# Will this change to a Trainium2 kernel pass its check?

The kernel runs 4 model parts in a row (aimv2, gmlpb, mamba370, rnnt) on the 8 cores of one Trainium2 chip. It is written with Tile and Bass and kept as a source tree under src/, which a build step joins into one file. The check builds it, runs it in the instruction-level simulator with the race detector on, and compares the outputs with a reference. The source before the change passes.

## The change

~~~diff
--- a/src/aimv2/attention.py
+++ b/src/aimv2/attention.py
@@ -9,7 +9,7 @@
 from src.common.lanes import Steps
 from src.common.pe import warm
 from src.common.section import behind, finished, section
-from src.gmlpb.position import pad, permute
+from src.gmlpb.position import Turn, pad, permute
 WEIGHTS = {1: "k", 2: "q", 5: "v"}
 FRONT = ("SQ0", "SQ1", "RT0", "SC0", "RT1", "T0", "SC1", "T1", "D0", "SQ2", "Wk", "D1", "RT2", "SC2", "k0a", "SQ3", "T2", "Wq", "RT3", "Ek0a",
          "D2", "q0a", "SC3", "SQ5", "T3", "Eq0a", "SQ4", "D3", "RT4", "SQ6", "SC4", "k0b", "SC5", "Ek0b", "T4", "SQ7", "q0b", "SQ8", "D4",
@@ -76,9 +76,13 @@
         s.need(nc.gpsimd, "SC9")
         own = own_rows(k, own_lane, pid)
         run(BACK)
-        warm(k, k.bank[0], 12)
+        turn = Turn(k)
+        turn.tiles(k.bank[0:4], 4)
+        warm(k, k.bank[4], 12)
+        turned = [turn.copy(*at) for at in ((nc.vector, k.dve), (nc.scalar, k.act)) * 2]
         s.need(nc.gpsimd, "V9", "q2")
         permute(k, range(4))
+        finished(k, "wposT", *turned[2:])
         finished(k, "send1a", s.at["PD1"])
         finished(k, "send1b", s.at["PD2"])
         finished(k, "recv2", (k.pool, padded))
--- a/src/aimv2/dense.py
+++ b/src/aimv2/dense.py
@@ -23,7 +23,7 @@
         k.stream.issue("wpg")
         ready = [own.last_turn(k.bank[6])]
         own.root()
-        turn.tiles(k.bank[4:6])
+        turn.tiles(k.bank[4:6], 0)
         for lane, c in ready:
             lane.hold(nc.tensor, c)
         gate_up.ahead(k, 0, (k.bank[0], k.bank[1]))
@@ -47,17 +47,14 @@
         nc.scalar.preload_act_table_set(LN_EXP)
         k.act(nc.scalar.activation(k["hf"][:], k["hdt"][:, 1, :], ACT.Exp))
         copied[0].hold(nc.tensor, copied[1])
-        k.dve.hold(nc.tensor, ready)
+        k.dve.hold(nc.tensor, ready[-2])
         halves = [(k.bank[b], slice(256 * i, 256 * i + 256)) for i, b in enumerate((0, 4))]
-        counts = [first_sums(k, 0, bank, cols=cols) for bank, cols in halves]
-        turn.tiles([k.bank[b] for b in (5, 7, 3, 6)])
+        counts = [first_sums(k, 0, bank, cols=cols, late=(gate_up.GROUPS[-1][0], ready[-1])) for bank, cols in halves]
         sums = gate_up.later(k, 0, (k.bank[1], k.bank[2]))
         ready = dense_in.norm_in(k, [lambda i=i, h=h: first_out(k, 0, *h, counts[i]) for i, h in enumerate(halves)], k.bank[4])
         k.stream.issue("down11")
         nc.scalar.preload_act_table_set(GELU)
         left = gate_up.later_out(k, 0, (k.bank[1], k.bank[2]), sums)
-        for engine, lane in ((nc.scalar, k.act), (nc.scalar, k.act), (nc.vector, k.dve), (nc.vector, k.dve)):
-            copied = turn.copy(engine, lane)
         k.io[0].hold(nc.tensor, rows)
         k.io[0].hold(nc.vector, rows)
         done = dense_in.second_half(k, ready, [k.bank[b] for b in (0, 4, 1)], left)
@@ -68,11 +65,10 @@
         finished(k, "gvn", (k.dve, send))
         nc.scalar.preload_act_table_set(GELU)
         banks = [k.bank[b] for b in (3, 6, 7, 5)]
-        copied[0].hold(nc.tensor, copied[1])
         k.act.hold(nc.tensor, done[0])
         counts = dense_in.first_half(k, banks)
         k.act.hold(nc.tensor, done[2])
-        turn.tiles(k.bank[0:2])
+        turn.tiles(k.bank[0:2], 2)
         sums = gate_up.later(k, 1, (k.bank[2], k.bank[4]))
         order_positions(k)
         dense_in.gelu_first(k, counts, banks)
--- a/src/aimv2/down.py
+++ b/src/aimv2/down.py
@@ -1,9 +1,11 @@
 from src.common.dims import ABC, ALU, D
 from src.common.section import finished
 TILES = 22
-def first_sums(k, n, bank, lo=0, hi=TILES, cols=slice(0, 512)):
+def first_sums(k, n, bank, lo=0, hi=TILES, cols=slice(0, 512), late=(TILES, 0)):
     nc = k.nc
     for f in range(lo, hi):
+        if f == late[0]:
+            k.dve.hold(nc.tensor, late[1])
         k.stream.ready(nc.tensor, f"down{n}{f // 8}")
         last = nc.tensor.matmul(bank[0:ABC, cols], k["hid"][:, f, 0:ABC], k[f"down{n}{f // 8}"][:, f % 8, cols], start=f == 0, stop=f == TILES - 1)
     return k.pe(last)
--- a/src/aimv2/gate_up.py
+++ b/src/aimv2/gate_up.py
@@ -66,5 +66,5 @@
         sg_read[g] = dve(nc.vector.tensor_tensor(hid[:, f0:f0 + cnt, 0:width], sg, view[1], ALU.mult))
         banks.give((act, c), (dve, sg_read[g]))
         behind(g)
-    return dve.n
+    return [sg_read[g] for g in range(len(GROUPS))]
 
--- a/src/gmlpb/dense_out.py
+++ b/src/gmlpb/dense_out.py
@@ -11,12 +11,13 @@
         gate = k["uT"][:].rearrange("p (c q) t -> p q c t", q=2)
         k.stream.ready(nc.tensor, "wout0", "wout1")
         for q in range(2):
-            if q:
-                dve.hold(nc.sync, c)
-                k.stream.issue("rin1")
-            c = dve(nc.vector.tensor_tensor(prod[:, 8 * q:8 * q + 8], k[f"recv3_{q}"][:], gate[:, q], ALU.mult))
-            dve.hold(nc.tensor, c)
             for core in range(8):
+                if core % 4 == 0:
+                    half = slice(core, core + 4)
+                    dve.hold(nc.tensor, dve(nc.vector.tensor_tensor(prod[:, 8 * q + core:8 * q + core + 4], k[f"recv3_{q}"][:, half], gate[:, q, half], ALU.mult)))
+                    if q == core == 0:
+                        dve.hold(nc.sync)
+                        k.stream.issue("rin1")
                 u = 2 * core + q
                 nc.tensor.matmul(k.bank[5][0:ABC, :], prod[:, 8 * q + core, :], k[f"wout{u // 8}"][:, u % 8, :], start=u == 0, stop=False)
         row = slice(96, 97)
--- a/src/gmlpb/position.py
+++ b/src/gmlpb/position.py
@@ -14,15 +14,14 @@
             k.stream.release(name, k.pool, c)
 class Turn:
     def __init__(self, k):
-        self.k, self.done, self.open = k, 0, []
-    def tiles(self, banks):
+        self.k, self.open = k, []
+    def tiles(self, banks, first):
         k = self.k
-        for bank in banks:
-            ps, t = bank[:].bitcast(BF16)[0:ABC, 0:768].rearrange("p (c t) -> p c t", c=8), self.done
+        for t, bank in enumerate(banks, first):
+            ps = bank[:].bitcast(BF16)[0:ABC, 0:768].rearrange("p (c t) -> p c t", c=8)
             for c in range(8):
                 last = k.nc.tensor.transpose(ps[:, c], k[f"wpp{t}"][:, c, :], k["ident"][0:ABC, 0:ABC])
             self.open.append((t, ps, k.pe(last)))
-            self.done += 1
     def copy(self, engine, lane):
         k = self.k
         t, ps, count = self.open.pop(0)
~~~

## Review

The diff moves the transposes of wpp4 to wpp7, which fill wposT, from dense.py into attention.py, splits the gate_up wait and reorders dense_out. This look starts at the hunk in attention.py: what stands ahead of and behind the new turn.tiles on banks 0 to 3, and which waits does the tensor engine already have there?

~~~text
$ cat -n src/aimv2/attention.py | sed -n '1,80p'
1	from src.aimv2.attend import Attend
2	from src.aimv2.config import TILES
3	from src.aimv2.loads import gain, own_rows, qkv_weight, x_tile
4	from src.aimv2.norm import Norm
5	from src.aimv2.qkv import Heads
6	from src.aimv2.scores import Scores
7	from src.common import consts, vectors
8	from src.common.dims import LN_EXP
9	from src.common.lanes import Steps
10	from src.common.pe import warm
11	from src.common.section import behind, finished, section
12	from src.gmlpb.position import pad, permute
13	WEIGHTS = {1: "k", 2: "q", 5: "v"}
14	FRONT = ("SQ0", "SQ1", "RT0", "SC0", "RT1", "T0", "SC1", "T1", "D0", "SQ2", "Wk", "D1", "RT2", "SC2", "k0a", "SQ3", "T2", "Wq", "RT3", "Ek0a",
15	         "D2", "q0a", "SC3", "SQ5", "T3", "Eq0a", "SQ4", "D3", "RT4", "SQ6", "SC4", "k0b", "SC5", "Ek0b", "T4", "SQ7", "q0b", "SQ8", "D4",
16	         "T5", "Eq0b", "RT6", "M0_0", "SC6", "V0", "D5", "SC7", "T6", "M1_0", "R0_0", "D6", "SQ9", "V1", "T7", "RT8", "M2_0", "R1_0", "V2",
17	         "D7", "SC8", "M3_0", "R2_0", "SC9", "T8", "R3_0", "k1", "D8", "Ek1", "T9", "D9", "M0_1", "R0_1", "V3", "M1_1", "R1_1", "EV0", "V4",
18	         "M2_1", "R2_1", "V5", "M3_1", "R3_1", "k2", "Ek2", "V6", "M0_2", "R0_2", "M1_2", "R1_2", "V7", "M2_2", "R2_2", "M3_2", "R3_2",
19	         "EV1", "q1", "CL0", "CP0", "Eq1")
20	BACK = ("S0_0", "CN0", "S0_1", "B0_0", "B0_1", "M4_0", "X0_0", "R4_0", "V8", "X0_1", "M5_0", "R5_0", "V9", "S0_2", "EV2", "B0_2", "M6_0",
21	        "X0_2", "R6_0", "P0_0", "S0_3", "M7_0", "B0_3", "R7_0", "P0_1", "X0_3", "M4_1", "R4_1", "S0_4", "B0_4", "M5_1", "R5_1", "X0_4",
22	        "P0_2", "M6_1", "R6_1", "P0_3", "M7_1", "R7_1", "P0_4", "M4_2", "R4_2", "M5_2", "R5_2", "q2", "Eq2", "M6_2", "R6_2", "M7_2", "R7_2",
23	        "S1_0", "S1_1", "CL1", "M8_0", "CP1", "CN1", "NA0", "R8_0", "PL0", "B1_0", "PD0", "B1_1", "X1_0", "M9_0", "R9_0", "X1_1", "S1_2",
24	        "B1_2", "M8_1", "R8_1", "P1_0", "X1_2", "M9_1", "R9_1", "P1_1", "S1_3", "B1_3", "M8_2", "R8_2", "X1_3", "P1_2", "M9_2", "R9_2",
25	        "CL2", "S1_4", "B1_4", "P1_3", "CP2", "X1_4", "CN2", "S2_0", "P1_4", "B2_0", "X2_0", "NA1", "S2_1", "B2_1", "X2_1", "S2_2", "B2_2",
26	        "PL1", "X2_2", "PD1", "P2_0", "S2_3", "B2_3", "P2_1", "X2_3", "S2_4", "B2_4", "P2_2", "X2_4", "P2_3", "P2_4", "NA2", "PL2", "PD2")
27	def attention(k):
28	    nc = k.nc
29	    with section(k, "aimv2_attention"):
30	        s = Steps(k)
31	        norm, heads, scores = Norm(k, s), Heads(k, s), Scores(k, s, (6, 7))
32	        attend = Attend(k, s, scores)
33	        nc.scalar.preload_act_table_set(LN_EXP)
34	        ready = consts.first(k)
35	        ga, w, own_lane, vector_lane = k.io[TILES], dict(zip("kqv", k.io[TILES + 1:TILES + 4])), k.io[TILES + 4], k.io[TILES + 5]
36	        for i in range(TILES):
37	            x_tile(k, i)
38	            if i == 0:
39	                gain(k, ga)
40	            if i in WEIGHTS:
41	                qkv_weight(k, WEIGHTS[i], w[WEIGHTS[i]])
42	        k.stream.issue("up4")
43	        k.pool.hold(nc.tensor, ready)
44	        k.pool.hold(nc.scalar, ready)
45	        k.pool.hold(nc.vector, ready)
46	        warm(k, k.bank[7], 8)
47	        ga.hold(nc.gpsimd)
48	        s.mark("ga", k.pool, nc.gpsimd.tensor_copy(k["ga"][:], k["garows"][:]))
49	        heads.scale("v", w["v"], nc.gpsimd, k.pool)
50	        steps = {"SQ": norm.square, "RT": norm.root, "SC": norm.scale, "T": norm.turn, "D": norm.drain, "V": heads.values, "EV": heads.values_out,
51	                 "M": scores.rows, "R": scores.reduce, "CL": scores.close, "CP": scores.spread, "CN": scores.spread_out,
52	                 "S": attend.score, "B": attend.bias, "X": attend.weights, "P": attend.product, "NA": attend.normalize, "PL": attend.turn, "PD": attend.place}
53	        def run(names):
54	            for name in names:
55	                if name[0] == "W":
56	                    heads.scale(name[1], w[name[1]], nc.vector, k.dve)
57	                elif name[0] in "kq":
58	                    heads.project(name)
59	                elif name[0:2] in ("Ek", "Eq"):
60	                    heads.project_out(name[1:])
61	                else:
62	                    kind = name.rstrip("0123456789_")
63	                    steps[kind](*[int(n) for n in name[len(kind):].split("_")])
64	        pid = nc.gpsimd.partition_id()
65	        rows = vectors.load(k, vector_lane, pid)
66	        run(FRONT)
67	        s.need(nc.gpsimd, "SQ7")
68	        k.pool.hold(nc.gpsimd)
69	        k.pool(nc.gpsimd.memset(k["v"][:, :, 128:129], 1.0))
70	        k.pool.hold(nc.tensor)
71	        consts.rest(k)
72	        k.pool.hold(nc.gpsimd)
73	        padded = pad(k, nc.gpsimd, k.pool, "recv2")
74	        k.pool.hold(nc.gpsimd)
75	        permute(k, range(4, 8))
76	        s.need(nc.gpsimd, "SC9")
77	        own = own_rows(k, own_lane, pid)
78	        run(BACK)
79	        warm(k, k.bank[0], 12)
80	        s.need(nc.gpsimd, "V9", "q2")
~~~

Line 75 calls permute(k, range(4, 8)) ahead of run(BACK) at line 78, and warm at line 79 uses k.bank[0]; these lines show no wait of the tensor engine on that permute. This look opens position.py from the diff: which engine writes the wpp tiles, and does permute or Turn make the tensor engine wait for them?

~~~text
$ cat -n src/gmlpb/position.py | sed -n '1,60p'
1	from src.common.dims import A, AB, ABC, BF16
2	def pad(k, engine, lane, name):
3	    return lane(engine.memset(k[name][ABC:128], 0.0))
4	def permute(k, tiles):
5	    g = k.nc.gpsimd
6	    for t in tiles:
7	        name = f"wp{t // 4}"
8	        k.stream.ready(g, name)
9	        src, out = k[name][:, t % 4, :], k[f"wpp{t}"]
10	        g.tensor_copy(out[:, :, 0:A].rearrange("p c (i j) -> p c i j", i=10), src[:, 0:480].rearrange("p (i c j) -> p c i j", i=10, c=8))
11	        g.tensor_copy(out[:, :, A:AB], src[:, 480:512].rearrange("p (c r) -> p c r", c=8))
12	        c = k.pool(g.tensor_copy(out[:, :, AB:ABC], src[:, 512:768].rearrange("p (c r) -> p c r", c=8)))
13	        if t % 4 == 3:
14	            k.stream.release(name, k.pool, c)
15	class Turn:
16	    def __init__(self, k):
17	        self.k, self.done, self.open = k, 0, []
18	    def tiles(self, banks):
19	        k = self.k
20	        for bank in banks:
21	            ps, t = bank[:].bitcast(BF16)[0:ABC, 0:768].rearrange("p (c t) -> p c t", c=8), self.done
22	            for c in range(8):
23	                last = k.nc.tensor.transpose(ps[:, c], k[f"wpp{t}"][:, c, :], k["ident"][0:ABC, 0:ABC])
24	            self.open.append((t, ps, k.pe(last)))
25	            self.done += 1
26	    def copy(self, engine, lane):
27	        k = self.k
28	        t, ps, count = self.open.pop(0)
29	        k.pe.hold(engine, count)
30	        copy = engine.copy if engine is k.nc.scalar else engine.tensor_copy
31	        return lane, lane(copy(k["wposT"][0:ABC, :, ABC * t:ABC * t + ABC], ps))
~~~

The GpSimd engine writes the wpp tiles in lines 10 to 12; permute returns no count and neither it nor Turn.tiles holds the tensor engine. The diff names wposT, wpp and finished. This look takes these names through src/: where are the tiles placed, and which lines touch wposT or wpp?

~~~text
$ grep -rnE 'wpos|wpp|"wp0"|"wp1"|def finished|def section|def behind|def warm|Turn\(|permute\(|turn\.(tiles|copy)' src
src/aimv2/dense.py:15:        own, turn = Own(k), Turn(k)
src/aimv2/dense.py:26:        turn.tiles(k.bank[4:6])
src/aimv2/dense.py:35:            copied = turn.copy(nc.scalar, k.act)
src/aimv2/dense.py:36:        def behind(g):
src/aimv2/dense.py:39:                pad(k, nc.vector, k.dve, "wposT")
src/aimv2/dense.py:53:        turn.tiles([k.bank[b] for b in (5, 7, 3, 6)])
src/aimv2/dense.py:60:            copied = turn.copy(engine, lane)
src/aimv2/dense.py:75:        turn.tiles(k.bank[0:2])
src/aimv2/dense.py:81:            turned = turn.copy(nc.vector, k.dve)
src/aimv2/dense.py:84:        finished(k, "wposT", turned)
src/aimv2/attention.py:75:        permute(k, range(4, 8))
src/aimv2/attention.py:81:        permute(k, range(4))
src/common/section.py:3:def section(k, name):
src/common/section.py:18:def finished(k, names, *at):
src/common/section.py:21:def behind(k):
src/common/pe.py:37:def warm(k, bank, n, columns=512):
src/gmlpb/plan.py:7:    **{f"wpp{i}": (WPP[i], [ABC, CORES, ABC], BF16) for i in range(8)},
src/gmlpb/plan.py:9:    "wposT": (W + 20480, [128, CORES, T], BF16),
src/gmlpb/position.py:4:def permute(k, tiles):
src/gmlpb/position.py:9:        src, out = k[name][:, t % 4, :], k[f"wpp{t}"]
src/gmlpb/position.py:23:                last = k.nc.tensor.transpose(ps[:, c], k[f"wpp{t}"][:, c, :], k["ident"][0:ABC, 0:ABC])
src/gmlpb/position.py:31:        return lane, lane(copy(k["wposT"][0:ABC, :, ABC * t:ABC * t + ABC], ps))
src/gmlpb/spatial.py:10:        recv, wposT, one = k["recv2"], k["wposT"], k["ones"]
src/gmlpb/spatial.py:18:                    mm = nc.tensor.matmul(ps[0:ABC, 0:384], recv[:, c, TILE * q:TILE * q + TILE], wposT[:, c, 384 * th:384 * th + 384], start=c == 0, stop=False)
src/mamba370/link.py:15:def behind(k, s):
~~~

The grep places wposT at W + 20480 and wpp at WPP in src/gmlpb/plan.py lines 7 and 9, and lists the Turn, permute and copy sites. This look opens that plan: what is WPP, and where does wposT start among the other names in this file?

~~~text
$ cat -n src/gmlpb/plan.py | sed -n '1,40p'
1	from src.common.arena import EXTRA, RECV
2	from src.common.arena import WORK as W
3	from src.common.dims import ABC, BF16, CORES, F32
4	from src.gmlpb.config import DIM, HALF, T
5	WPP = [W + 12352, W + 13888, W + 16640, W + 18176, *(EXTRA + 1536 * i for i in range(4))]
6	PLAN = {
7	    **{f"wpp{i}": (WPP[i], [ABC, CORES, ABC], BF16) for i in range(8)},
8	    "y1": (W + 15552, [ABC, DIM], BF16),
9	    "wposT": (W + 20480, [128, CORES, T], BF16),
10	    "gs": (W + 41728, [ABC, HALF], BF16),
11	    "bs": (W + 44800, [ABC, HALF], BF16),
12	    "brow": (W + 47872, [128, HALF], BF16),
13	    "gxn": (W + 50976, [ABC, DIM], BF16),
14	    "ghT": (W + 52000, [128, 4, ABC], BF16),
15	    "gstats": (W + 52768, [ABC, 32], F32),
16	    "gv": (W + 52896, [ABC, HALF], BF16),
17	    "send3_0": (W + 52896, [ABC, CORES, ABC], BF16),
18	    "send3_1": (W + 54432, [ABC, CORES, ABC], BF16),
19	    "prod": (W + 55968, [ABC, 16, ABC], BF16),
20	    "gvn": (W + 59040, [ABC, HALF], BF16),
21	    "uT": (W + 62112, [ABC, 16, ABC], BF16),
22	    "recv2": (RECV + 2560, [128, CORES, 192], BF16),
23	    "recv3_0": (RECV + 5632, [ABC, CORES, ABC], BF16),
24	    "recv3_1": (RECV + 7168, [ABC, CORES, ABC], BF16),
25	}
~~~

The plan shows wposT at W + 20480, which early writes may now share with an attention tile. This look asks over src/aimv2: where are the byte offsets of the attention tiles set, and which plan entries lie near wposT?

~~~text
$ grep -rnE '^ +\**\{?"[A-Za-z0-9_{}]+": \(|^ +\*\*\{f"|^[A-Z_, ]+ = .*[0-9]{3,}|import .*\bW\b|^W\b|\bWPP\b' src/aimv2
src/aimv2/config.py:2:T, DIM, SCALE = 1280, 1024, 0.088388348
src/aimv2/config.py:4:CHUNKS = {"0a": (0, 256), "0b": (256, 256), "1": (512, 512), "2": (1024, 256)}
src/aimv2/config.py:5:BLOCKS = [(0, 512), (512, 512), (1024, 256)]
src/aimv2/config.py:7:CLASSES = [(0, 0, 480, "send1a", 0, 8, 0, A), (0, 480, 32, "send1a", 0, 8, A, B), (1, 0, 256, "send1a", 0, 8, AB, C),
src/aimv2/plan.py:3:from src.common.arena import WORK as W
src/aimv2/plan.py:7:    "hT": (W, [128, 8, T], BF16),
src/aimv2/plan.py:8:    "wqkv": (W + 20480, [128, 3, 8, 128], BF16),
src/aimv2/plan.py:9:    "qT": (W + 26624, [128, T], BF16),
src/aimv2/plan.py:10:    "kT": (W + 29184, [128, T], BF16),
src/aimv2/plan.py:11:    "v": (W + 31744, [128, 10, 132], BF16),
src/aimv2/plan.py:12:    "garows": (W + 34400, [128, 8], BF16),
src/aimv2/plan.py:13:    "ga": (W + 34400 + 256, [128, 8], F32),
src/aimv2/plan.py:14:    "stats1": (W + 34688, [128, 2, 16], F32),
src/aimv2/plan.py:15:    "junk": (W + 34816, [128, DIM], BF16),
src/aimv2/plan.py:16:    "squares": (W + 31744, [128, DIM], BF16),
src/aimv2/plan.py:17:    **{f"xn{i}": (W + 36864 + 2048 * i, [128, DIM], BF16) for i in range(XN)},
src/aimv2/plan.py:18:    **{f"xt{i}": (W + 45056 + 2048 * i, [128, DIM], BF16) for i in range(TILES)},
src/aimv2/plan.py:19:    **{f"pT{i}": (W + 38912 + 1024 * i, [128, 512], BF16) for i in range(PT)},
src/aimv2/plan.py:20:    "diag": (W + 47104, [128, 4, 128], BF16),
src/aimv2/plan.py:21:    "nmb0": (W + 48128, [128, 512], BF16),
src/aimv2/plan.py:22:    "nmb1": (W + 49152, [128, 512], BF16),
src/aimv2/plan.py:23:    "mixn": (W + 50176, [128, 4, 128], BF16),
src/aimv2/plan.py:24:    "send1a": (RECV + 14848, [128, 8, ABC], BF16),
src/aimv2/plan.py:25:    "send1b": (EXTRA + 6144, [128, 8, D], BF16),
src/aimv2/plan.py:26:    "mx": (CONST + 5216, [128, 10, 4], F32),
src/aimv2/plan.py:27:    "nm": (CONST + 5376, [128, 10], F32),
src/aimv2/plan.py:28:    "rinv": (CONST + 5440, [128, 12], F32),
src/aimv2/plan.py:29:    "recv1a": (RECV, [128, 8, ABC], BF16),
src/aimv2/plan.py:30:    "recv1b": (RECV + 1536, [128, 8, D], BF16),
src/aimv2/plan.py:31:    "x1_0": (W, [ABC, DIM], F32),
src/aimv2/plan.py:32:    "x1_1": (W + 4096, [128, 512], F32),
src/aimv2/plan.py:33:    "h2_0": (W + 6144, [ABC, DIM], BF16),
src/aimv2/plan.py:34:    "h2_1": (W + 8192, [128, 512], BF16),
src/aimv2/plan.py:35:    "h2T": (W + 9216, [128, 8, OWN], BF16),
src/aimv2/plan.py:36:    "y0_0": (W + 12352, [ABC, DIM], BF16),
src/aimv2/plan.py:37:    "y0_1": (W + 14400, [128, 512], BF16),
src/aimv2/plan.py:38:    "stats2": (W + 15424, [128, 16], F32),
src/aimv2/plan.py:39:    "hid": (W + 32768, [128, 22, OWN], BF16),
src/aimv2/plan.py:40:    "sg0": (W + 39808, [128, 3, OWN], BF16),
src/aimv2/plan.py:41:    "sg1": (W + 40768, [128, 3, OWN], BF16),
(48 lines in all)
~~~

The plans put wposT at W + 20480, and wqkv, qT, kT and v begin at W + 20480, 26624, 29184 and 31744. Hazards: wposT over live attention tiles, banks 0 to 4 still read, wpp4 to wpp7 unordered, gate_up's last bank, rin1's place. Line 32 of attention.py names Attend: which banks and engines do its steps use, and does the tensor engine wait on k.pool after permute?

~~~text
$ cat -n src/aimv2/attend.py | sed -n '1,80p'
1	from src.aimv2.config import BLOCKS, CLASSES, SCALE
2	from src.aimv2.plan import PT
3	from src.aimv2.qkv import chunk
4	from src.common.dims import A, ACT, ALU, BF16, CORES, STEPS
5	PAIRS = ((0, 1), (2, 3))
6	SUMS = (4, 5)
7	class Attend:
8	    def __init__(self, k, s, scores):
9	        self.k, self.s, self.scores, self.pairs, self.slot = k, s, scores, 0, {}
10	    def score(self, b, g):
11	        k, s, nc, (c0, n) = self.k, self.s, self.k.nc, BLOCKS[b]
12	        s.need(nc.tensor, *sorted({chunk("q", t) for t in range(c0 // 128, (c0 + n) // 128)}), chunk("k", 2 * g))
13	        pair = self.slot[b, g] = PAIRS[self.pairs % 2]
14	        self.pairs += 1
15	        for i, bank in enumerate(pair):
16	            r = 2 * g + i
17	            s.take(nc.tensor, bank, f"X{b}_{g}")
18	            last = nc.tensor.matmul(k.bank[bank][:, 0:n], k["kT"][:, 128 * r:128 * r + 128], k["qT"][:, c0:c0 + n], start=True, stop=False)
19	        s.mark(f"S{b}_{g}", k.pe, last)
20	    def bias(self, b, g):
21	        k, s, nc, n = self.k, self.s, self.k.nc, BLOCKS[b][1]
22	        s.need(nc.tensor, f"CN{b}")
23	        for i, bank in enumerate(self.slot[b, g]):
24	            row = slice(32 * i, 32 * i + 1)
25	            last = nc.tensor.matmul(k.bank[bank][:, 0:n], k["ones"][row, :], k[f"nmb{b % 2}"][row, 0:n], start=False, stop=True)
26	        s.mark(f"B{b}_{g}", k.pe, last)
27	    def weights(self, b, g):
28	        k, s, nc, n = self.k, self.s, self.k.nc, BLOCKS[b][1]
29	        s.need(nc.scalar, f"B{b}_{g}")
30	        for i, bank in enumerate(self.slot[b, g]):
31	            slot = (2 * g + i + 2 * b) % PT
32	            s.take(nc.scalar, f"pT{slot}", f"P{b}_{g}")
33	            last = nc.scalar.activation(k[f"pT{slot}"][:, 0:n], k.bank[bank][:, 0:n], ACT.Exp, scale=SCALE)
34	        s.mark(f"X{b}_{g}", k.act, last)
35	    def product(self, b, g):
36	        k, s, nc, nt = self.k, self.s, self.k.nc, BLOCKS[b][1] // 128
37	        s.need(nc.tensor, f"X{b}_{g}", f"EV{g // 2}")
38	        if g == 0:
39	            for bank in SUMS:
40	                s.take(nc.tensor, bank, f"NA{b}")
41	        for i in range(2):
42	            r = 2 * g + i
43	            for t in range(nt):
44	                out = k.bank[SUMS[t // 2]][:, 256 * (t % 2):256 * (t % 2) + 129]
45	                last = nc.tensor.matmul(out, k[f"pT{(r + 2 * b) % PT}"][:, 128 * t:128 * t + 128], k["v"][:, r, 0:129], start=r == 0 and t % 2 == 0,
46	                                        stop=r == 9 and t % 2 == 1, skip_group_check=True)
47	        s.mark(f"P{b}_{g}", k.pe, last)
48	    def normalize(self, b):
49	        k, s, nc, nt = self.k, self.s, self.k.nc, BLOCKS[b][1] // 128
50	        s.need(nc.vector, f"P{b}_4")
51	        for h in range(nt // 2):
52	            k.dve(nc.vector.reciprocal(k["rinv"][:, 4 * b + 2 * h:4 * b + 2 * h + 2], k.bank[SUMS[h]][:].rearrange("p (t f) -> p t f", t=2)[:, :, 128]))
53	        k.dve.hold(nc.vector)
54	        s.take(nc.vector, "mixn", f"PL{b}")
55	        for t in range(nt):
56	            src = k.bank[SUMS[t // 2]][:, 256 * (t % 2):256 * (t % 2) + 128]
57	            last = nc.vector.tensor_scalar(k["mixn"][:, t, :], src, k["rinv"][:, 4 * b + t:4 * b + t + 1], None, ALU.mult)
58	        s.mark(f"NA{b}", k.dve, last)
59	    def turn(self, b):
60	        k, s, nc, nt = self.k, self.s, self.k.nc, BLOCKS[b][1] // 128
61	        s.need(nc.tensor, f"NA{b}")
62	        ps = self.scores.take(f"PL{b}", f"PD{b}")[:].bitcast(BF16)
63	        for t in range(nt):
64	            last = nc.tensor.transpose(ps[:, 128 * t:128 * t + 128], k["mixn"][:, t, :], k["ident"][:])
65	        s.mark(f"PL{b}", k.pe, last)
66	    def place(self, b):
67	        k, s, nc = self.k, self.s, self.k.nc
68	        s.need(nc.vector, f"PL{b}")
69	        ps = k.bank[self.scores.bank[f"PL{b}"]][:].bitcast(BF16)
70	        for blk, lo, cols, name, core, cores, off, w in CLASSES:
71	            if blk == b:
72	                out, cells = k[name][:, core:core + cores, off:off + w], ps[:, lo:lo + cols]
73	                if w == A:
74	                    out, cells = out.rearrange("p c (i j) -> p c i j", i=STEPS), cells.rearrange("p (i c j) -> p c i j", i=STEPS, c=CORES)
75	                else:
76	                    cells = cells.rearrange("p (c l) -> p c l", l=w)
77	                last = nc.vector.tensor_copy(out, cells)
78	        s.mark(f"PD{b}", k.dve, last)
~~~

attend.py answers the banks: score uses banks 0 to 3, product 4 and 5; P2_4 waits for X2_4 (line 37), PL2 for NA2 (line 61). Nothing there makes the tensor engine wait for GpSimd. The wpp4 to wpp7 hazard from position.py is open: which lines of src/aimv2 write with GpSimd or hold an engine on k.pool, and could one order permute before turn.tiles?

~~~text
$ grep -rnE 'nc\.gpsimd|k\.pool|lane is|"pool"' src/aimv2
src/aimv2/attention.py:43:        k.pool.hold(nc.tensor, ready)
src/aimv2/attention.py:44:        k.pool.hold(nc.scalar, ready)
src/aimv2/attention.py:45:        k.pool.hold(nc.vector, ready)
src/aimv2/attention.py:47:        ga.hold(nc.gpsimd)
src/aimv2/attention.py:48:        s.mark("ga", k.pool, nc.gpsimd.tensor_copy(k["ga"][:], k["garows"][:]))
src/aimv2/attention.py:49:        heads.scale("v", w["v"], nc.gpsimd, k.pool)
src/aimv2/attention.py:64:        pid = nc.gpsimd.partition_id()
src/aimv2/attention.py:67:        s.need(nc.gpsimd, "SQ7")
src/aimv2/attention.py:68:        k.pool.hold(nc.gpsimd)
src/aimv2/attention.py:69:        k.pool(nc.gpsimd.memset(k["v"][:, :, 128:129], 1.0))
src/aimv2/attention.py:70:        k.pool.hold(nc.tensor)
src/aimv2/attention.py:72:        k.pool.hold(nc.gpsimd)
src/aimv2/attention.py:73:        padded = pad(k, nc.gpsimd, k.pool, "recv2")
src/aimv2/attention.py:74:        k.pool.hold(nc.gpsimd)
src/aimv2/attention.py:76:        s.need(nc.gpsimd, "SC9")
src/aimv2/attention.py:80:        s.need(nc.gpsimd, "V9", "q2")
src/aimv2/attention.py:84:        finished(k, "recv2", (k.pool, padded))
src/aimv2/loads.py:24:    lane.dma(nc.gpsimd.dma_start(out=abc[0:A, :], in_=x[0:480, :].rearrange("(i r) f -> i r f", i=10)[:, bass.ds(pid * 6, 6), :]))
src/aimv2/loads.py:26:        lane.dma(nc.gpsimd.dma_start(out=out, in_=x[lo:hi, :][bass.ds(pid * n, n), :]))
src/aimv2/loads.py:28:        lane.dma(nc.gpsimd.dma_start(out=d[D * n:D * n + D, :], in_=x[768:1280, 512 * n:512 * n + 512][bass.ds(pid * D, D), :]))
src/aimv2/loads.py:29:        lane.dma(nc.gpsimd.dma_start(out=k["gm_1"][D * n:D * n + D, :], in_=g[512 * n:512 * n + 512].partition_broadcast(D)))
src/aimv2/loads.py:30:    lane.dma(nc.gpsimd.dma_start(out=k["gm_0"][:], in_=g.partition_broadcast(ABC)))
~~~

The list shows k.pool holding the tensor engine at lines 43 and 70 of attention.py, both ahead of permute at line 75, with none later in src/aimv2. Section, named in the first grep, may order what lies between. This look greps src/common: what do section, hold and need wait on?

~~~text
$ grep -rnE 'def |hold|wait|return|for |if |sem|pool|barrier|self\.n|drain' src/common
src/common/section.py:3:def section(k, name):
src/common/section.py:4:    for lane in k.lanes:
src/common/section.py:10:        ends = [(lane, lane.n) for lane in k.lanes if lane.n and lane not in k.loose]
src/common/section.py:11:        for tensor_name, tensor in k.used.items():
src/common/section.py:12:            for lane, count in k.early.get(tensor_name, ends):
src/common/section.py:13:                done.setdefault((lane.sem, count), []).append(tensor[:])
src/common/section.py:14:        for lane in k.lanes:
src/common/section.py:15:            if lane.n:
src/common/section.py:16:                done.setdefault((lane.sem, lane.n), [])
src/common/section.py:18:def finished(k, names, *at):
src/common/section.py:19:    for n in [names] if isinstance(names, str) else names:
src/common/section.py:21:def behind(k):
src/common/section.py:25:    if k.pool.n:
src/common/section.py:26:        k.pool.hold(k.nc.gpsimd)
src/common/section.py:27:        k.pool(k.nc.gpsimd.memset(t[64:65, 0:1], 0.0))
src/common/kit.py:5:    def __init__(self, k):
src/common/kit.py:7:    def __getitem__(self, b):
src/common/kit.py:8:        if isinstance(b, slice):
src/common/kit.py:9:            return [self[i] for i in range(8)[b]]
src/common/kit.py:10:        if self.k.used is not None:
src/common/kit.py:12:        return self.k.arena.bank[b]
src/common/kit.py:14:    def __init__(self, tc, ins, outs, plans):
src/common/kit.py:15:        self.tc, self.nc = tc, tc.nc
src/common/kit.py:16:        self.ins, self.outs = {n: t[:] for n, t in ins.items()}, [o[:] for o in outs]
src/common/kit.py:19:        self.plan = {n: p for plan in plans for n, p in plan.items()}
src/common/kit.py:22:        self.pe, self.act, self.dve, self.pool = self.engine_lanes = [Lane(tc, n) for n in ("pe", "act", "dve", "pool")]
src/common/kit.py:23:        self.io = [Lane(tc, f"io{i}") for i in range(16)]
src/common/kit.py:26:    def place(self, name, offset, shape, dtype=BF16):
src/common/kit.py:28:        if self.used is not None:
src/common/kit.py:30:        return t
src/common/kit.py:31:    def __getitem__(self, name):
src/common/kit.py:32:        if name not in self.kept:
src/common/kit.py:33:            return self.place(name, *self.plan[name])
src/common/kit.py:34:        if self.used is not None:
src/common/kit.py:36:        return self.kept[name]
src/common/outputs.py:4:def _tokens(t, n):
src/common/outputs.py:8:    return [(a, t[0:A, :]), (b, t[A:AB, :])] + ([(c, t[AB:ABC, :])] if n == ABC else [])
src/common/outputs.py:9:def _last(t):
src/common/outputs.py:11:    return [(part(n), t[D * n:D * n + D, :]) for n in range(2)]
src/common/outputs.py:12:def _halves(t):
(187 lines in all)
~~~

Those lines of section.py show counts gathered at a section's ends for the tensors it used, but not how hold and need wait; 187 lines were cut to 40. The diff's hold and attention.py's Steps import point to src/common/lanes.py. On which semaphore and count does hold wait, and can need or take reach a GpSimd count without naming k.pool?

~~~text
$ cat -n src/common/lanes.py | sed -n '1,75p'
1	class Lane:
2	    def __init__(self, tc, name):
3	        self.sem, self.n, self.seen = tc.alloc_semaphore(name), 0, {}
4	    def restart(self):
5	        self.n, self.seen = 0, {}
6	    def __call__(self, inst, by=1):
7	        inst.then_inc(self.sem, by)
8	        self.n += by
9	        return self.n
10	    def dma(self, inst):
11	        return self(inst, 16)
12	    def hold(self, engine, count=None):
13	        count = self.n if count is None else count
14	        if count > self.seen.get(engine.engine, 0):
15	            engine.wait_ge(self.sem, count)
16	            self.seen[engine.engine] = count
17	class Ring:
18	    def __init__(self, items):
19	        self.items, self.turn = list(items), -1
20	        self.credit = [None] * len(self.items)
21	    def take(self, *engines):
22	        self.turn += 1
23	        credit = self.credit[self.turn % len(self.items)]
24	        for lane, count in credit or ():
25	            for engine in engines:
26	                lane.hold(engine, count)
27	        return self.items[self.turn % len(self.items)]
28	    def give(self, *credit):
29	        self.credit[self.turn % len(self.items)] = credit
30	class Steps:
31	    def __init__(self, k):
32	        self.k, self.at, self.reader = k, {}, {}
33	    def need(self, engine, *names):
34	        for name in names:
35	            lane, count = self.at[name]
36	            lane.hold(engine, count)
37	    def mark(self, name, lane, inst):
38	        self.at[name] = (lane, lane(inst))
39	    def take(self, engine, buffer, reader):
40	        if buffer in self.reader:
41	            self.need(engine, self.reader[buffer])
42	        self.reader[buffer] = reader
~~~

Lane.hold waits on its own semaphore and count; Steps.need reaches GpSimd only through a mark on k.pool, so nothing here hides a wait. The wpp4 to wpp7 hazard now turns on attention's other waits. This look lists them from its qkv, scores, norm and attend imports: which lanes does the tensor engine wait on, and does any stream tile stand between?

~~~text
$ grep -rnE '(hold|need|take|ready)\((k\.|self\.k\.)?nc\.tensor|GROUPS|banks\.(take|give)|engine_lanes|stream\.ready' src/aimv2
src/aimv2/down.py:7:        k.stream.ready(nc.tensor, f"down{n}{f // 8}")
src/aimv2/down.py:20:            k.stream.ready(nc.tensor, f"down{n}{f // 8}")
src/aimv2/norm.py:32:        s.need(nc.tensor, f"SC{i}")
src/aimv2/norm.py:33:        s.take(nc.tensor, i % 2, f"D{i}")
src/aimv2/project.py:11:            k.stream.ready(nc.tensor, f"wo{h // 4}")
src/aimv2/project.py:31:        k.act.hold(nc.tensor, self.squared)
src/aimv2/project.py:37:        k.dve.hold(nc.tensor, self.last_scaled)
src/aimv2/project.py:56:            k.dve.hold(nc.tensor, self.scaled[n])
src/aimv2/dense.py:28:            lane.hold(nc.tensor, c)
src/aimv2/dense.py:49:        copied[0].hold(nc.tensor, copied[1])
src/aimv2/dense.py:50:        k.dve.hold(nc.tensor, ready)
src/aimv2/dense.py:61:        k.io[0].hold(nc.tensor, rows)
src/aimv2/dense.py:71:        copied[0].hold(nc.tensor, copied[1])
src/aimv2/dense.py:72:        k.act.hold(nc.tensor, done[0])
src/aimv2/dense.py:74:        k.act.hold(nc.tensor, done[2])
src/aimv2/attention.py:43:        k.pool.hold(nc.tensor, ready)
src/aimv2/attention.py:70:        k.pool.hold(nc.tensor)
src/aimv2/scores.py:10:        self.s.take(self.k.nc.tensor, b, reader)
src/aimv2/scores.py:14:        s.need(nc.tensor, chunk("q", t), *sorted({chunk("k", r) for r in range(c0 // 128, (c0 + n) // 128)}))
src/aimv2/scores.py:33:        s.need(k.nc.tensor, f"CL{b}")
src/aimv2/attend.py:12:        s.need(nc.tensor, *sorted({chunk("q", t) for t in range(c0 // 128, (c0 + n) // 128)}), chunk("k", 2 * g))
src/aimv2/attend.py:17:            s.take(nc.tensor, bank, f"X{b}_{g}")
src/aimv2/attend.py:22:        s.need(nc.tensor, f"CN{b}")
src/aimv2/attend.py:37:        s.need(nc.tensor, f"X{b}_{g}", f"EV{g // 2}")
src/aimv2/attend.py:40:                s.take(nc.tensor, bank, f"NA{b}")
src/aimv2/attend.py:61:        s.need(nc.tensor, f"NA{b}")
src/aimv2/qkv.py:20:        s.need(nc.tensor, "W" + name[0], *[f"D{i}" for i in range(c0 // 128, (c0 + n) // 128)])
src/aimv2/qkv.py:21:        s.take(nc.tensor, BANK[name], "E" + name)
src/aimv2/qkv.py:32:        s.need(nc.tensor, "Wv", f"D{i}")
src/aimv2/qkv.py:34:            s.take(nc.tensor, VBANK[g], f"EV{g}")
src/aimv2/gate_up.py:6:GROUPS = AHEAD + WHOLE + PART
src/aimv2/gate_up.py:20:            k.stream.ready(k.nc.tensor, name)
src/aimv2/gate_up.py:52:        lane.hold(nc.tensor, c)
src/aimv2/gate_up.py:54:    for g, (f0, cnt) in enumerate(GROUPS):
src/aimv2/gate_up.py:55:        pair = banks.take(nc.tensor)
src/aimv2/gate_up.py:67:        banks.give((act, c), (dve, sg_read[g]))
~~~

The list shows no stream wait in attention's qkv, scores or attend, and marks named W, SC, D, E, EV, CL, CN, X and NA; no k.pool.hold in it follows line 75, so the wpp4 to wpp7 hazard stays unguarded. For the diff's ready[-2], this look opens gate_up.py: which groups use which banks, and do GROUPS' hid columns fit the late wait?

~~~text
$ cat -n src/aimv2/gate_up.py | sed -n '1,70p'
1	from src.common.dims import ABC, ACT, ALU, D, OWN
2	from src.common.lanes import Ring
3	AHEAD = [(0, 3), (3, 3)]
4	WHOLE = [(6, 2)]
5	PART = [(8, 5), (13, 5), (18, 4)]
6	GROUPS = AHEAD + WHOLE + PART
7	LATER = [(8, 4), (12, 5), (17, 5)]
8	FIRST, LAST, ALL = (0, ABC), (ABC, D), (0, OWN)
9	def _weight(k, which, f):
10	    if f < 20:
11	        name = f"{('gate', 'up')[which]}{f // 4}"
12	        return name, k[name][:, :, 128 * (f % 4):128 * (f % 4) + 128]
13	    return "gu5", k["gu5"][:, which, :, 128 * (f - 20):128 * (f - 20) + 128]
14	def _sums(k, pair, tiles, tokens, width, free=True):
15	    (f0, cnt), (t0, n) = tiles, tokens
16	    for f in range(f0, f0 + cnt):
17	        counts = []
18	        for which in range(2):
19	            name, w = _weight(k, which, f)
20	            k.stream.ready(k.nc.tensor, name)
21	            at = width * (f - f0) + (t0 if width == OWN else 0)
22	            for kt in range(8):
23	                last = k.nc.tensor.matmul(pair[which][:, at:at + n], w[:, kt, :], k["h2T"][:, kt, t0:t0 + n], start=kt == 0, stop=kt == 7)
24	            if f == f0 + cnt - 1 or f % 4 == 3:
25	                counts.append(k.pe(last))
26	        if free and (f % 4 == 3 or f == 21):
27	            for m in ("gate", "up") if f < 20 else ():
28	                k.stream.release(f"{m}{f // 4}", k.pe, k.pe.n)
29	            if f == 21:
30	                k.stream.release("gu5", k.pe, k.pe.n)
31	    return counts
32	def ahead(k, g, pair):
33	    _sums(k, pair, AHEAD[g], LAST, OWN, False)
34	def later(k, g, pair):
35	    return _sums(k, pair, LATER[g], LAST, D)
36	def later_out(k, g, pair, counts):
37	    nc, (f0, cnt) = k.nc, LATER[g]
38	    view = [p[:, 0:D * cnt].rearrange("p (i t) -> p i t", t=D) for p in pair]
39	    th, part = k["dth"][:, 0:cnt], k["dpart"][:, 0:cnt]
40	    k.pe.hold(nc.scalar, counts[0])
41	    k.dve.hold(nc.scalar)
42	    c = k.act(nc.scalar.activation(th, view[0], ACT.Tanh, scale=0.5))
43	    k.act.hold(nc.vector, c)
44	    k.dve(nc.vector.scalar_tensor_tensor(part, th, 1.0, view[0], ALU.add, ALU.mult))
45	    k.pe.hold(nc.vector, counts[1])
46	    k.dve.hold(nc.vector)
47	    return k.dve(nc.vector.scalar_tensor_tensor(k["hid"][:, f0:f0 + cnt, ABC:OWN], part, 0.5, view[1], ALU.mult, ALU.mult))
48	def gate_up(k, ready, behind):
49	    nc, act, dve, hid = k.nc, k.act, k.dve, k["hid"]
50	    banks = Ring([(k.bank[2 * i], k.bank[2 * i + 1]) for i in range(2)])
51	    for lane, c in ready:
52	        lane.hold(nc.tensor, c)
53	    sg_read = {}
54	    for g, (f0, cnt) in enumerate(GROUPS):
55	        pair = banks.take(nc.tensor)
56	        tokens, width = (FIRST, OWN) if g < 2 else (ALL, OWN) if g < 3 else (FIRST, ABC)
57	        read = _sums(k, pair, (f0, cnt), tokens, width, g < 3)
58	        sg = k[f"sg{g % 2}"][:].rearrange("p i t -> p (i t)")[:, 0:width * cnt].rearrange("p (i t) -> p i t", t=width)
59	        view = [p[:, 0:width * cnt].rearrange("p (i t) -> p i t", t=width) for p in pair]
60	        k.pe.hold(nc.scalar, read[0])
61	        if g >= 2:
62	            dve.hold(nc.scalar, sg_read[g - 2])
63	        c = act(nc.scalar.activation(sg, view[0], ACT.Silu))
64	        act.hold(nc.vector, c)
65	        k.pe.hold(nc.vector, read[1])
66	        sg_read[g] = dve(nc.vector.tensor_tensor(hid[:, f0:f0 + cnt, 0:width], sg, view[1], ALU.mult))
67	        banks.give((act, c), (dve, sg_read[g]))
68	        behind(g)
69	    return dve.n
~~~

gate_up.py lines 50 to 69: two pairs alternate, so groups 4 and 5 use banks 0 to 1 and 2 to 3; ready[-2] covers bank 0 and hid below 18, and 18 meets the late wait. The diff's earlier issue of rin1 in dense_out remains: where do rin1, recv3_0, prod and uT lie, and which lines of src/ touch rin1?

~~~text
$ grep -rnE 'rin1|rin\{|"rin|RIN|recv3|RECV =|RECV,|EXTRA =|WORK =|CONST =|STREAM =|, RECV|"prod"|"uT"' src
src/aimv2/plan.py:2:from src.common.arena import CONST, EXTRA, RECV
src/aimv2/plan.py:28:    "rinv": (CONST + 5440, [128, 12], F32),
src/aimv2/plan.py:29:    "recv1a": (RECV, [128, 8, ABC], BF16),
src/aimv2/attend.py:52:            k.dve(nc.vector.reciprocal(k["rinv"][:, 4 * b + 2 * h:4 * b + 2 * h + 2], k.bank[SUMS[h]][:].rearrange("p (t f) -> p t f", t=2)[:, :, 128]))
src/aimv2/attend.py:57:            last = nc.vector.tensor_scalar(k["mixn"][:, t, :], src, k["rinv"][:, 4 * b + t:4 * b + t + 1], None, ALU.mult)
src/schedule.py:31:    exchange.send(k, *[(k[f"recv3_{q}"][:], k[f"send3_{q}"][:], "R f S t -> S f R t") for q in range(2)])
src/common/arena.py:5:CONST = 0
src/common/arena.py:6:RECV = 6 * KB
src/common/arena.py:7:WORK = 22 * KB
src/common/arena.py:8:RING = 86 * KB
src/common/arena.py:11:EXTRA = RING + SLOT * SLOTS
src/common/stream.py:1:from src.common.arena import RING, SLOT, SLOTS
src/common/stream.py:24:        return self.k.place(name, RING + SLOT * s, shape)
src/gmlpb/dense_in.py:73:            last = k.nc.scalar.activation(k["uT"][:, u0 + i, :], banks[g][0:ABC, TILE * i:TILE * i + TILE], ACT.Gelu_apprx_tanh, bias=k["ucols"][:, u0 + i:u0 + i + 1])
src/gmlpb/plan.py:1:from src.common.arena import EXTRA, RECV
src/gmlpb/plan.py:19:    "prod": (W + 55968, [ABC, 16, ABC], BF16),
src/gmlpb/plan.py:21:    "uT": (W + 62112, [ABC, 16, ABC], BF16),
src/gmlpb/plan.py:23:    "recv3_0": (RECV + 5632, [ABC, CORES, ABC], BF16),
src/gmlpb/plan.py:24:    "recv3_1": (RECV + 7168, [ABC, CORES, ABC], BF16),
src/gmlpb/dense_out.py:10:        prod, y = k["prod"], k["y1"]
src/gmlpb/dense_out.py:11:        gate = k["uT"][:].rearrange("p (c q) t -> p q c t", q=2)
src/gmlpb/dense_out.py:16:                k.stream.issue("rin1")
src/gmlpb/dense_out.py:17:            c = dve(nc.vector.tensor_tensor(prod[:, 8 * q:8 * q + 8], k[f"recv3_{q}"][:], gate[:, q], ALU.mult))
src/mamba370/plan.py:1:from src.common.arena import EXTRA, RECV
src/rnnt/drive.py:7:    k.stream.ready(nc.tensor, "rin0", "rin1")
src/rnnt/drive.py:14:                last = mm(k, out[:, t], k[f"rin{kt // 2}"][:, kt % 2, gate, 128 * t:128 * t + 128], xT[:, kt, 0:A], kt == 0, kt == 3)
src/rnnt/drive.py:18:        k.stream.release(f"rin{h}", pe, pe.n)
src/rnnt/loads.py:6:GATES = [(f"rin{h}", [128, 2, 3, 512], _gates("rnnt_w_in", h)) for h in range(2)]
~~~

The grep answers the rin1 question: stream.py line 24 puts stream tiles at RING + SLOT * s, while recv3_0 lies from RECV and prod and uT from WORK. Bank 4 to 7 reuse in dense.py was not read and stays open. The question left for the run: does the detector report wpp4 to wpp7, which the tensor engine reads without a wait on GpSimd after permute?

## Verdict

1. The change moves the transposes of wpp4 to wpp7 from dense.py lines 53 (wpp4, wpp5) and 75 (wpp6, wpp7) into attention's own section, after run(BACK).
2. GpSimd writes those tiles in permute (position.py lines 10 to 12), called at attention.py line 75. Before, the reader sat outside attention; section.py lines 10 to 13 gather end counts per tensor, which likely ordered it.
3. Now nothing read orders them: the k.pool.hold calls on the tensor engine are at attention.py lines 43 and 70, both before permute, and the Wv mark that qkv.py line 32 needs comes from line 49, also before it. Without a given count, hold waits for the count reached when it is called (lanes.py line 13). Later waits are on marks of other steps; no k.pool mark in src/aimv2 follows line 75.
4. Banks 0 to 3: P2_4 waits for X2_4 (attend.py line 37). Bank 4: PL2 waits for NA2 (line 61). Closed.
5. wposT, from W + 20480, overlies wqkv, qT, kT and v; the attend.py reads of qT, kT and v are matmuls ahead of the transposes, and copy holds their count (position.py line 29). Closed for those reads; readers of wqkv were not read.
6. ready[-2]: group 5 uses banks 2 and 3, and f = 18 meets the late wait. Closed.
7. rin1 lies in RING (stream.py line 24), away from recv3_0. Closed.
8. Banks 3 and 5 to 7 in dense.py, after the dropped hold, were not read: open, likely harmless.
9. Step 3 weighs most: the transposes race with permute's writes.

Forecast: data race.

## The check

~~~text
tile_stack_aimv2_gmlpb_mamba370_rnnt.py: 49 modules, 2102 lines
E   concourse.bass_interp.WorkerRaceCondition: Worker process crashed during simulation: 1 (exit code 1), 2 (exit code 1), 3 (exit code 1), 4 (exit code 1), 5 (exit code 1), 6 (exit code 1), 7 (exit code 1), 8 (exit code 1)
E   Worker 1 raised bass_rust.RaceCondition: Single-core race (core 0)
E   READ(timed_kernel/wpp4_697) without proper synchronization with prior op WRITE(timed_kernel/wpp4_697) which is Pool instruction #57, but this READ is only synchronized with Pool instructions through #40.
E   Prior Instruction I-698 :  PL TensorCopy wait:S[slot1]>=96 out=[dt.bfloat16@timed_kernel/wpp4_697_set:[[768, 96], [96, 8], [1, 60]]] in=[dt.bfloat16@timed_kernel/wp1_143_set:[[3072, 96], [6, 8], [48, 10], [1, 6]]]  layer=timed_kernel
E   Current Instruction I-1133 :  PE Matmult out=[dt.bfloat16@bank0_set:[[1024, 96], [1, 96]]] in=[dt.bfloat16@timed_kernel/ident_103_set:[[128, 96], [1, 96]], dt.bfloat16@timed_kernel/wpp4_697_set:[[768, 96], [1, 96]]] start_tensor_calc=True stop_tensor_calc=True is_transpose=True tile_size=(128, 128) tile_position=(0, 0)  layer=timed_kernel
E   Prior WRITE AP: PhysicalAccessPattern(ap=[[768, 96], [96, 8], [1, 60]], offset=0, dtype=dt.bfloat16, dynamic_ap_info=None, memref='timed_kernel/wpp4_697', memsetref='timed_kernel/wpp4_697_set', shape_register=None, bass_ap=None)
E   Current READ AP: PhysicalAccessPattern(ap=[[768, 96], [1, 96]], offset=0, dtype=dt.bfloat16, dynamic_ap_info=None, memref='timed_kernel/wpp4_697', memsetref='timed_kernel/wpp4_697_set', shape_register=None, bass_ap=None)
E   Shadow view of prior WRITE:255
E   Shadow view of current READ:590
E   Prior Instruction Traceback:
E     File "test_sim_stack_aimv2_gmlpb_mamba370_rnnt.py", line 1161, in test_tile_stack_aimv2_gmlpb_mamba370_rnnt
E       _rtest()
E     File "test_sim_stack_aimv2_gmlpb_mamba370_rnnt.py", line 867, in test_tile_stack_aimv2_gmlpb_mamba370_rnnt
E       _ret = tile_stack_aimv2_gmlpb_mamba370_rnnt_kernel(tc, ins, outs)
E     File "src/main.py:26, in tile_stack_aimv2_gmlpb_mamba370_rnnt_kernel
E       schedule__run(k)
E     File "src/schedule.py:25, in schedule__run
E       aimv2_attention__attention(k)
E     File "src/aimv2/attention.py:75, in aimv2_attention__attention
E       gmlpb_position__permute(k, range(4, 8))
E     File "src/gmlpb/position.py:10, in gmlpb_position__permute
E       g.tensor_copy(out[:, :, 0:common_dims__A].rearrange("p c (i j) -> p c i j", i=10), src[:, 0:480].rearrange("p (i c j) -> p c i j", i=10, c=8))
E   Current Instruction Traceback:
E     File "test_sim_stack_aimv2_gmlpb_mamba370_rnnt.py", line 1161, in test_tile_stack_aimv2_gmlpb_mamba370_rnnt
E       _rtest()
E     File "test_sim_stack_aimv2_gmlpb_mamba370_rnnt.py", line 867, in test_tile_stack_aimv2_gmlpb_mamba370_rnnt
E       _ret = tile_stack_aimv2_gmlpb_mamba370_rnnt_kernel(tc, ins, outs)
E     File "src/main.py:26, in tile_stack_aimv2_gmlpb_mamba370_rnnt_kernel
E       schedule__run(k)
E     File "src/schedule.py:25, in schedule__run
E       aimv2_attention__attention(k)
E     File "src/aimv2/attention.py:80, in aimv2_attention__attention
E       turn.tiles(k.bank[0:4], 4)
E     File "src/gmlpb/position.py:23, in tiles
E       last = k.nc.tensor.transpose(ps[:, c], k[f"wpp{t}"][:, c, :], k["ident"][0:common_dims__ABC, 0:common_dims__ABC])
E   caused by RuntimeError: in instruction I-1133: OpDebugInfo(OpDebugInfoData { op_name: None, tensorizer_id: None, filename: Some("tile_stack_aimv2_gmlpb_mamba370_rnnt.py"), lineno: Some(758), bass_funcname: Some("gmlpb_position__Turn.tiles"), kernel_name: Some("test_tile_stack_aimv2_gmlpb_mamba370_rnnt:timed_kernel"), 
E   (The other workers' errors are in this exception's `raised`, and on stderr.)
1 failed
~~~

## Finding the cause

The run answered the question: the race detector reports wpp4, written by Pool instruction 57 from line 75 and read by the tensor engine, which is synchronized through Pool instruction 40. A wait before turn.tiles would order it. Banks 3 and 5 to 7 were left open; the diff's hunks lead to dense.py: which banks lost a wait there?

~~~text
$ cat -n src/aimv2/dense.py | sed -n '12,84p'
12	def dense(k):
13	    nc = k.nc
14	    with section(k, "aimv2_dense"):
15	        own, turn = Own(k), Turn(k)
16	        rows = constants(k, k.io[0])
17	        k.stream.issue("wzv")
18	        own.last_sums()
19	        own.sums(0)
20	        own.last_root()
21	        c = own.sums(1)
22	        k.pe.hold(nc.sync, c)
23	        k.stream.issue("wpg")
24	        ready = [own.last_turn(k.bank[6])]
25	        own.root()
26	        turn.tiles(k.bank[4:6], 0)
27	        for lane, c in ready:
28	            lane.hold(nc.tensor, c)
29	        gate_up.ahead(k, 0, (k.bank[0], k.bank[1]))
30	        ready += own.turn((k.bank[7], k.bank[6]))
31	        gate_up.ahead(k, 1, (k.bank[2], k.bank[3]))
32	        k.stream.take(nc.vector)
33	        nc.scalar.preload_act_table_set(SILU)
34	        for _ in range(2):
35	            copied = turn.copy(nc.scalar, k.act)
36	        def behind(g):
37	            if g == 0:
38	                vectors.turn(k, k.bank[6:8])
39	                pad(k, nc.vector, k.dve, "wposT")
40	            if g in ISSUE:
41	                k.stream.issue(ISSUE[g])
42	            if g == 1:
43	                weights.halves(k)
44	            if 2 <= g <= 4:
45	                weights.fold(k, g - 2)
46	        ready = gate_up.gate_up(k, ready, behind)
47	        nc.scalar.preload_act_table_set(LN_EXP)
48	        k.act(nc.scalar.activation(k["hf"][:], k["hdt"][:, 1, :], ACT.Exp))
49	        copied[0].hold(nc.tensor, copied[1])
50	        k.dve.hold(nc.tensor, ready[-2])
51	        halves = [(k.bank[b], slice(256 * i, 256 * i + 256)) for i, b in enumerate((0, 4))]
52	        counts = [first_sums(k, 0, bank, cols=cols, late=(gate_up.GROUPS[-1][0], ready[-1])) for bank, cols in halves]
53	        sums = gate_up.later(k, 0, (k.bank[1], k.bank[2]))
54	        ready = dense_in.norm_in(k, [lambda i=i, h=h: first_out(k, 0, *h, counts[i]) for i, h in enumerate(halves)], k.bank[4])
55	        k.stream.issue("down11")
56	        nc.scalar.preload_act_table_set(GELU)
57	        left = gate_up.later_out(k, 0, (k.bank[1], k.bank[2]), sums)
58	        k.io[0].hold(nc.tensor, rows)
59	        k.io[0].hold(nc.vector, rows)
60	        done = dense_in.second_half(k, ready, [k.bank[b] for b in (0, 4, 1)], left)
61	        nc.scalar.preload_act_table_set(LN_EXP)
62	        c = dense_in.norm_second(k, done)
63	        ready = dense_in.rstd_second(k, c)
64	        send = dense_in.scale_second(k, ready)
65	        finished(k, "gvn", (k.dve, send))
66	        nc.scalar.preload_act_table_set(GELU)
67	        banks = [k.bank[b] for b in (3, 6, 7, 5)]
68	        k.act.hold(nc.tensor, done[0])
69	        counts = dense_in.first_half(k, banks)
70	        k.act.hold(nc.tensor, done[2])
71	        turn.tiles(k.bank[0:2], 2)
72	        sums = gate_up.later(k, 1, (k.bank[2], k.bank[4]))
73	        order_positions(k)
74	        dense_in.gelu_first(k, counts, banks)
75	        gelued = k.act.n
76	        for _ in range(2):
77	            turned = turn.copy(nc.vector, k.dve)
78	        last = k.pe.n
79	        end = gate_up.later_out(k, 1, (k.bank[2], k.bank[4]), sums)
80	        finished(k, "wposT", turned)
81	        finished(k, ["bank0", "bank1"], turned, (k.pe, last))
82	        finished(k, "bank2", (k.dve, end), (k.pe, last))
83	        finished(k, "bank3", (k.act, gelued), (k.pe, last))
~~~

dense.py answers for the dropped hold: both copies of banks 4 and 5 are on the scalar engine, and line 49 makes the tensor engine wait for the second before first_half at line 69 takes banks 3, 6, 7 and 5. Readers of banks 6 and 7 in Own and vectors.turn were not read. Does one wait on k.pool ahead of turn.tiles cure the race?

The message names a READ of wpp4 by PE instruction I-1133 (attention.py line 80, turn.tiles on banks 0 to 3) without order after a WRITE of wpp4 by Pool instruction 57 (I-698), the first tensor_copy of permute(k, range(4, 8)) at line 75, position.py line 10. The tensor engine is synchronized with Pool only through instruction 40. Its last wait on k.pool is line 70, whose count precedes permute, and the marks that run(BACK) waits on carry no later Pool count. The change's turn.tiles(k.bank[0:4], 4) in attention moved the read from dense's section into the section of the writer, and Turn.tiles adds no wait. One wait at that place, on the count after permute(k, range(4, 8)), restores the order.

~~~diff
--- a/src/aimv2/attention.py
+++ b/src/aimv2/attention.py
@@ -77,6 +77,7 @@
         own = own_rows(k, own_lane, pid)
         run(BACK)
         turn = Turn(k)
+        k.pool.hold(nc.tensor)
         turn.tiles(k.bank[0:4], 4)
         warm(k, k.bank[4], 12)
         turned = [turn.copy(*at) for at in ((nc.vector, k.dve), (nc.scalar, k.act)) * 2]
~~~

The check likely passes: the wait covers the Pool count of permute(k, range(4, 8)) and stands before permute(k, range(4)), so it cannot wait on the later permutes. The weakest point is the reuse of banks 6 and 7 in dense.py, whose earlier readers were not all read.

~~~text
tile_stack_aimv2_gmlpb_mamba370_rnnt.py: 49 modules, 2103 lines
Relative error of output 0 in the simulator: 3.362e-03
Relative error of output 1 in the simulator: 5.368e-03
Relative error of output 2 in the simulator: 7.170e-03
Relative error of output 3 in the simulator: 8.425e-03
1 passed
~~~

## Why

The change moves the transposes of wpp4 to wpp7 from the section of src/aimv2/dense.py into that of src/aimv2/attention.py. There permute(k, range(4, 8)) has GpSimd write these tiles (src/gmlpb/position.py lines 10 to 12), but the tensor engine's last wait on k.pool stands before that call, and Turn.tiles adds none. The run raised RaceCondition: the tensor engine read wpp4, written by Pool instruction 57, while synchronized only through 40. The version that passed differs from it by one line, k.pool.hold(nc.tensor) ahead of turn.tiles(k.bank[0:4], 4), so the two runs isolate the missing wait.

In these runs, transposing wpp4 to wpp7 in attention's section failed without a tensor-engine wait on k.pool after permute(k, range(4, 8)) and held with one; the source before the change held with those transposes in dense's section.

Read before the verdict: src/aimv2/attention.py:1-80, src/gmlpb/position.py:1-60, src/gmlpb/plan.py:1-40, src/aimv2/attend.py:1-80, src/common/lanes.py:1-75, src/aimv2/gate_up.py:1-70.
